# Will this change to a Trainium2 kernel pass its check?

The kernel runs 3 model parts in a row (electra, cnx2, lstm) on the 8 cores of one Trainium2 chip. It is written with Tile and Bass and kept as a source tree under src/, which a build step joins into one file. The check builds it, runs it in the instruction-level simulator with the race detector on, and compares the outputs with a reference. The source before the change passes.

## The change

~~~diff
--- a/src/common/env.py
+++ b/src/common/env.py
@@ -19,6 +19,7 @@
     stream: Any = None
     ranks: dict = field(default_factory=dict)
     side: Any = None
+    pipes: dict = field(default_factory=dict)
     next_round: Any = None
     dram: dict = field(default_factory=dict)
     def tile(self, name):
--- /dev/null
+++ b/src/common/pipeline.py
@@ -0,0 +1,52 @@
+from collections import defaultdict
+from contextlib import contextmanager
+class Section:
+    def __init__(self, env, semaphores):
+        self.env, self.sems, self.counts = env, semaphores, dict.fromkeys(semaphores, 0)
+        self.touched = defaultdict(dict)
+        self.emptied, self.waited = {}, {}
+    def _wait(self, engine, after):
+        queue = getattr(self.env.nc, engine)
+        for sem, value in after:
+            if self.waited.get((engine, id(sem)), 0) < value and sem is not self.sems[engine]:
+                queue.wait_ge(sem, value)
+                self.waited[engine, id(sem)] = value
+    def _signal(self, engine, inst):
+        self.counts[engine] += 1
+        inst.then_inc(self.sems[engine], 1)
+        return self.sems[engine], self.counts[engine]
+    def _touch(self, engine, tiles):
+        for t in tiles:
+            self.touched[engine][t.name] = t
+    def fill(self, ps, matmuls, tiles, signal=True, after=()):
+        self._wait("tensor", [*after, *self.emptied.pop(ps.name, ())])
+        for out, lhsT, rhs, start, stop in matmuls:
+            inst = self.env.nc.tensor.matmul(out, lhsT=lhsT, rhs=rhs, start=start, stop=stop)
+        self._touch("tensor", [ps, *tiles])
+        return self._signal("tensor", inst) if signal else None
+    def run(self, engine, thunk, tiles, after=(), empties=(), signal=True):
+        self._wait(engine, after)
+        inst = thunk()
+        self._touch(engine, [*tiles, *empties])
+        if not signal:
+            return None
+        token = self._signal(engine, inst)
+        for ps in empties:
+            self.emptied.setdefault(ps.name, []).append(token)
+        return token
+    def done(self):
+        return {(self.sems[e], self.counts[e]): [t[:] for t in tiles.values()] for e, tiles in self.touched.items()}
+class Pipeline:
+    def __init__(self, env, name):
+        self.env, self.name = env, name
+        self.sems = {engine: env.tc.alloc_semaphore(f"{name}_{engine}") for engine in ("tensor", "scalar", "vector")}
+    @contextmanager
+    def section(self, name):
+        done = {}
+        with self.env.tc.tile_critical(name=f"{self.name}_{name}", done=done):
+            section = Section(self.env, self.sems)
+            yield section
+            done |= section.done()
+def accumulate(out, pairs):
+    return [(out, lhsT, rhs, k == 0, k == len(pairs) - 1) for k, (lhsT, rhs) in enumerate(pairs)]
+
--- a/src/lstm/recur.py
+++ b/src/lstm/recur.py
@@ -1,10 +1,11 @@
 from src.common.env import ACT, ALU
 from src.lstm.config import BANKS, GATES, GROUPS, KT, SEQ, WIDE, XK, slot
-def share(env, i):
-    hT = env.tile("l_hT")[:, i % 2, :]
-    env.nc.vector.transpose(hT, env.tile("l_h")[:])
+def share_first(env):
+    env.nc.vector.transpose(env.tile("l_hT")[:, 0, :], env.tile("l_h")[:])
+    send(env, 0)
+def send(env, i):
     out = env.tile("l_trail")[:, i].rearrange("p q b s -> p q (b s)")
-    env.exchange.gather(out, hT, "R (q u) c -> S (R u) q c", sizes={"u": 16})
+    env.exchange.gather(out, env.tile("l_hT")[:, i % 2, :], "R (q u) c -> S (R u) q c", sizes={"u": 16})
 def spots(ps):
     return [(ps[SEQ * j : SEQ * (j + 1)], slice(WIDE * j, WIDE * (j + 1))) for j in range(GROUPS)]
 def drive(env, i):
@@ -17,18 +18,21 @@
             nc.tensor.matmul(out, lhsT=x[:, k, i * SEQ : (i + 1) * SEQ], rhs=w_in[:, k, :, cols], start=False, stop=False)
     return ps
 def step(env, i, ps):
-    nc, trail, back = env.nc, env.tile("l_trail"), env.tile("l_back")
+    nc, trail, back, i_slot = env.nc, env.tile("l_trail"), env.tile("l_back"), i
+    act, gc, tmp, h, hT = (env.tile(f"l_{n}") for n in ("act", "gc", "tmp", "h", "hT"))
+    matmuls = []
     for kt in range(KT):
         q, b = slot(kt)
-        for out, cols in spots(ps):
-            nc.tensor.matmul(out, lhsT=trail[:, i, q, b, :], rhs=back[:, kt, :, cols], start=False, stop=kt == KT - 1)
-    act, gc, tmp, h = env.tile("l_act"), env.tile("l_gc"), env.tile("l_tmp"), env.tile("l_h")
-    nc.scalar.activation(act[:, 0:2], ps[:, 0:2], ACT.Sigmoid)
-    nc.scalar.activation(gc[:, 0], ps[:, 2], ACT.Tanh)
-    nc.scalar.activation(act[:, 2], ps[:, 3], ACT.Sigmoid)
-    nc.vector.tensor_tensor(tmp[:, 0:2], act[:, 0:2], gc[:], ALU.mult)
-    nc.vector.tensor_tensor(gc[:, 1], tmp[:, 0], tmp[:, 1], ALU.add)
-    nc.scalar.activation(tmp[:, 2], gc[:, 1], ACT.Tanh)
-    nc.vector.tensor_tensor(h[:, :WIDE], act[:, 2], tmp[:, 2], ALU.mult)
-    share(env, i + 1)
+        matmuls += [(out, trail[:, i_slot, q, b, :], back[:, kt, :, cols], False, kt == KT - 1) for out, cols in spots(ps)]
+    with env.pipes["chain"].section(f"step_{i}") as s:
+        full = s.fill(ps, matmuls, [trail, back])
+        s.run("scalar", lambda: nc.scalar.activation(act[:, 0:2], ps[:, 0:2], ACT.Sigmoid), [act], [full], signal=False)
+        gate = s.run("scalar", lambda: nc.scalar.activation(gc[:, 0], ps[:, 2], ACT.Tanh), [gc], signal=True)
+        s.run("scalar", lambda: nc.scalar.activation(act[:, 2], ps[:, 3], ACT.Sigmoid), [act], empties=[ps])
+        s.run("vector", lambda: nc.vector.tensor_tensor(tmp[:, 0:2], act[:, 0:2], gc[:], ALU.mult), [act, gc, tmp], [gate], signal=False)
+        cell = s.run("vector", lambda: nc.vector.tensor_tensor(gc[:, 1], tmp[:, 0], tmp[:, 1], ALU.add), [tmp, gc])
+        squash = s.run("scalar", lambda: nc.scalar.activation(tmp[:, 2], gc[:, 1], ACT.Tanh), [gc, tmp], [cell])
+        s.run("vector", lambda: nc.vector.tensor_tensor(h[:, :WIDE], act[:, 2], tmp[:, 2], ALU.mult), [act, tmp, h], [squash], signal=False)
+        s.run("vector", lambda: nc.vector.transpose(hT[:, (i + 1) % 2, :], h[:]), [h, hT])
+    send(env, i + 1)
 
--- a/src/schedule.py
+++ b/src/schedule.py
@@ -7,6 +7,7 @@
 from src.common.arena import Arena
 from src.common.env import BF16
 from src.common.exchange import Exchange
+from src.common.pipeline import Pipeline
 from src.common.stream import LIMIT, Stream
 from src.common.warm import warm
 from src.common.weave import Side
@@ -48,13 +49,14 @@
 def next_round(env):
     env.exchange.close()
     open_second_round(env)
-    l_recur.share(env, 0)
+    l_recur.share_first(env)
 def run(env, stack):
     nc, tc = env.nc, env.tc
     env.arena = Arena(tc, stack, settle(PLAN), ORDER)
     print("SBUF bytes per partition:", env.arena.used)
     env.exchange, env.stream, env.side = Exchange(env), Stream(env), Side()
     env.next_round = lambda: next_round(env)
+    env.pipes = {name: Pipeline(env, name) for name in ("chain", "side")}
     with tc.manual_schedule():
         e_load.first(env)
         consts.make(env)
~~~

## Review

Nothing has been printed yet apart from the change, which moves the LSTM step into a critical section with hand-placed semaphores. The question for this call is how src/lstm/recur.py sets up drive, step and their callers' tiles before the change.

~~~text
$ cat -n src/lstm/recur.py | sed -n '1,60p'
1	from src.common.env import ACT, ALU
2	from src.lstm.config import BANKS, GATES, GROUPS, KT, SEQ, WIDE, XK, slot
3	def share(env, i):
4	    hT = env.tile("l_hT")[:, i % 2, :]
5	    env.nc.vector.transpose(hT, env.tile("l_h")[:])
6	    out = env.tile("l_trail")[:, i].rearrange("p q b s -> p q (b s)")
7	    env.exchange.gather(out, hT, "R (q u) c -> S (R u) q c", sizes={"u": 16})
8	def spots(ps):
9	    return [(ps[SEQ * j : SEQ * (j + 1)], slice(WIDE * j, WIDE * (j + 1))) for j in range(GROUPS)]
10	def drive(env, i):
11	    nc, x, w_in, b_in = env.nc, env.tile("l_x"), env.tile("l_in"), env.tile("l_bin")
12	    ps = env.arena.turn(BANKS["gates"], [128, GATES, WIDE], name="gates")
13	    for out, cols in spots(ps):
14	        nc.tensor.matmul(out, lhsT=env.tile("ones")[0:1, :SEQ], rhs=b_in[:, :, cols], start=True, stop=False)
15	    for k in range(XK):
16	        for out, cols in spots(ps):
17	            nc.tensor.matmul(out, lhsT=x[:, k, i * SEQ : (i + 1) * SEQ], rhs=w_in[:, k, :, cols], start=False, stop=False)
18	    return ps
19	def step(env, i, ps):
20	    nc, trail, back = env.nc, env.tile("l_trail"), env.tile("l_back")
21	    for kt in range(KT):
22	        q, b = slot(kt)
23	        for out, cols in spots(ps):
24	            nc.tensor.matmul(out, lhsT=trail[:, i, q, b, :], rhs=back[:, kt, :, cols], start=False, stop=kt == KT - 1)
25	    act, gc, tmp, h = env.tile("l_act"), env.tile("l_gc"), env.tile("l_tmp"), env.tile("l_h")
26	    nc.scalar.activation(act[:, 0:2], ps[:, 0:2], ACT.Sigmoid)
27	    nc.scalar.activation(gc[:, 0], ps[:, 2], ACT.Tanh)
28	    nc.scalar.activation(act[:, 2], ps[:, 3], ACT.Sigmoid)
29	    nc.vector.tensor_tensor(tmp[:, 0:2], act[:, 0:2], gc[:], ALU.mult)
30	    nc.vector.tensor_tensor(gc[:, 1], tmp[:, 0], tmp[:, 1], ALU.add)
31	    nc.scalar.activation(tmp[:, 2], gc[:, 1], ACT.Tanh)
32	    nc.vector.tensor_tensor(h[:, :WIDE], act[:, 2], tmp[:, 2], ALU.mult)
33	    share(env, i + 1)
~~~

The lines showed that drive writes the gates tile with start=True matmuls for the bias and accumulates onto it, and step finishes it; no section and no hand-placed wait stands in these lines. Hazards opened: Section counts restart at zero on semaphores shared by sections, gates and trail readiness at entry, and same-engine vector reads without waits. Where do lib/concourse and docs define the tile_critical contract?

~~~text
$ grep -rnE 'tile_critical|alloc_semaphore\(' lib/concourse
(library or docs, not printed)
~~~

The earlier lines showed the step's tiles but no caller of drive or step. Which lines of src call drive, step and share, use the gates bank or the l_ tiles, and already use critical sections or semaphores?

~~~text
$ grep -rnE 'l_recur|recur\.|tile_critical|semaphore|"gates"|l_hT|l_gc|l_h"|l_trail|\.side\b' src
src/electra/chain.py:17:    side = env.side
src/cnx2/chain.py:17:        env.side.go(name, quanta)
src/cnx2/chain.py:20:    env.side.add("electra emit a", e_emit.emit(env, FIRST))
src/cnx2/chain.py:45:    env.side.finish("electra emit a")
src/cnx2/plan.py:35:    "c_y": ([128, CT, OWN], BF16, "c_fold_1", "l_recur"),
src/cnx2/plan.py:36:    "c_rows": ([OWN, C], BF16, "c_emit", "l_recur"),
src/schedule.py:20:from src.lstm import recur as l_recur
src/schedule.py:26:LATE = {"e_attend_b": "c_up_0", "e_rows_b": "c_emit", "e_emit_a": "c_fold_1", "e_emit_b": "l_recur", "c_emit_": "l_recur"}
src/schedule.py:46:    names = ["l_xin", "l_trail", "l_rows", *(f"l_{t}_{i}" for i in range(len(CHUNKS)) for t in ("all_stats", "hin", "hall"))]
src/schedule.py:51:    l_recur.share(env, 0)
src/schedule.py:56:    env.exchange, env.stream, env.side = Exchange(env), Stream(env), Side()
src/schedule.py:71:        env.side.add("lstm prepare", l_load.prepare(env))
src/common/stream.py:11:        self.rings = [[env.tc.alloc_semaphore(f"stream_{k}_{n}") for n in range(RING)] for k in range(2)]
src/common/stream.py:20:        with self.env.tc.tile_critical(name=f"stream_{self.turn}", done=done):
src/lstm/recur.py:4:    hT = env.tile("l_hT")[:, i % 2, :]
src/lstm/recur.py:5:    env.nc.vector.transpose(hT, env.tile("l_h")[:])
src/lstm/recur.py:6:    out = env.tile("l_trail")[:, i].rearrange("p q b s -> p q (b s)")
src/lstm/recur.py:12:    ps = env.arena.turn(BANKS["gates"], [128, GATES, WIDE], name="gates")
src/lstm/recur.py:20:    nc, trail, back = env.nc, env.tile("l_trail"), env.tile("l_back")
src/lstm/recur.py:25:    act, gc, tmp, h = env.tile("l_act"), env.tile("l_gc"), env.tile("l_tmp"), env.tile("l_h")
src/lstm/chain.py:8:    side, projection = env.side, tail.Projection(env)
src/lstm/chain.py:19:    ps = recur.drive(env, 0)
src/lstm/chain.py:21:        recur.step(env, i, ps)
src/lstm/chain.py:24:            ps = recur.drive(env, i + 1)
src/lstm/config.py:22:BANKS = {"prepare": (5, 6), "gates": (0, 1), "proj": (2, 3), "flip": (4,), "up": (5,), "down": (6,)}
src/lstm/tail.py:23:            nc.tensor.matmul(out, lhsT=env.tile("l_trail")[:, i + 1, q, b, :], rhs=env.tile("l_wo")[:, kt, :], start=False, stop=kt == KT - 1)
src/lstm/plan.py:7:    "l_xin": ([128, 8, XK, 48], BF16, "c_fold_1", "l_recur"),
src/lstm/plan.py:8:    "l_x": ([128, XK, 384], BF16, "c_fold_1", "l_recur"),
src/lstm/plan.py:9:    "l_in": ([128, XK, GATES, OWN], BF16, "c_load", "l_recur"),
src/lstm/plan.py:11:    "l_back": ([128, KT, GATES, OWN], BF16, "c_load", "l_recur"),
src/lstm/plan.py:12:    "l_bin": ([1, GATES, OWN], BF16, "c_load", "l_recur"),
src/lstm/plan.py:21:    "l_gc": ([128, 2, WIDE], F32, "c_load", "l_recur"),
src/lstm/plan.py:22:    "l_h": ([128, 64], BF16, "c_load", "l_recur"),
src/lstm/plan.py:23:    "l_hT": ([128, 2, 64], BF16, "c_load", "l_recur"),
src/lstm/plan.py:24:    "l_trail": ([128, STEPS + 1, 8, 2, SEQ], BF16, "c_fold_1", "l_tail"),
src/lstm/plan.py:25:    "l_act": ([128, 3, WIDE], F32, "l_recur", "l_recur"),
src/lstm/plan.py:26:    "l_tmp": ([128, 3, WIDE], F32, "l_recur", "l_recur"),
src/lstm/plan.py:32:        f"l_z_{i}": ([n, OWN], F32, "l_recur", "l_tail"),
src/lstm/plan.py:33:        f"l_stats_{i}": ([n, 6], F32, "l_recur", "l_tail"),
src/lstm/plan.py:35:        f"l_small_{i}": ([n, 4], F32, "l_recur", "l_tail"),
(49 lines in all)
~~~

The two greps showed tile_critical declared at tile_rust.pyi line 849 and alloc_semaphore at line 734; src/common/stream.py lines 11 to 20 already combine semaphores with done=, and src/lstm/chain.py lines 19 to 24 alternate step and drive. What does the tile_critical contract say about entry waits, done values and semaphore resets?

~~~text
$ cat -n lib/concourse/tile_rust.pyi | sed -n '846,925p'
(library or docs, not printed)
~~~

The stub at lines 849 to 855 gave only the signature of tile_critical, so entry waits, done values and resets stay unanswered. Which docs lines describe the critical body's boundary, done=, the semaphore count across sections, and reads after writes on one engine?

~~~text
$ grep -rnE 'tile_critical|done=|same engine|own engine|in order.*engine|same-engine|semaphores? .*(clear|reset|zero)|(clear|reset|zero)s? .*semaphore' docs
(library or docs, not printed)
~~~

The grep pointed to 02-tile.md lines 118 to 175 for section rules and to 02-vector-engine.md lines 325 to 355 for consecutive vector instructions; section values count from the entry, so the restarting Section counts match. Which waits must the body place itself, even within one engine, and what does done= release?

~~~text
$ cat -n docs/trainium-docs/programming-models/02-tile.md | sed -n '116,178p'
(library or docs, not printed)
~~~

The page answered: with done=, Tile orders the body's instructions behind previous accesses to their operand tensors and counts listed semaphores from the entry, while accesses inside a body are the kernel's to order, even on one engine. One open hazard is l_tmp: the unsignalled multiply writes it and the add reads it, both on vector. What do lines 318 to 375 say about such pairs?

~~~text
$ cat -n docs/trainium-docs/engines/02-vector-engine.md | sed -n '318,375p'
(library or docs, not printed)
~~~

Lines 323 to 357 showed stale reads, measured on trn2 with relaxed ordering, in two cases of consecutive vector instructions without a semaphore; the drain does not make such a read safe, and raw Bass code has to place the semaphore itself. The hang rule concerns pairs whose first instruction takes two SBUF tensors with unlike start quadrants. Section counts are closed, same-engine pairs are open. Which library lines show how the race detector treats accesses on one engine?

~~~text
$ grep -rnE '(race|detector).*(same.engine|own engine|one engine|program order|in.order|read.after.write|RAW)|(same.engine|one engine|program order|read.after.write|RAW\b).*(race|detector)|(strict|relaxed)_ordering|same_engine' lib/concourse
(library or docs, not printed)
~~~

The result did not show the detector's treatment of one engine; its two hits, tile_rust.pyi line 423 and tile_autobufs.py line 1568, concern pools and numbering. Which docs lines say what the race detector reports or misses, including two consecutive accesses on one engine?

~~~text
$ grep -rnE '[Rr]ace detector|detect_race|race_detect' docs
(library or docs, not printed)
~~~

The grep pointed to 04-gpsimd-engine.md line 145, where the detector reports an unwaited pair in raw code, and to 02-psum.md line 206, where it checks bank and quadrant across engines. Is the pair around line 145 one of two instructions on one engine, and does it extend to vector?

~~~text
$ cat -n docs/trainium-docs/engines/04-gpsimd-engine.md | sed -n '128,150p'
(library or docs, not printed)
~~~

Lines 133 to 145 showed the reported pair is two GpSimd instructions on one engine; they did not extend it to vector, so that hazard stays open. Hazards on gates memory reuse and on trail arrival also remain. How do the src/common lines allocate bank tiles, and how does gather read l_hT and order its arrival?

~~~text
$ grep -rnE 'alloc|pool|def turn|def gather|release|wait|_inc|remote|enter_context|\.gather|handshake|collective|transfer' src/common
src/common/arena.py:32:        self.sbuf = stack.enter_context(tc.tile_pool(name="arena", bufs=1))
src/common/arena.py:33:        self.psum = stack.enter_context(tc.tile_pool(name="banks", bufs=1, space=bass.MemoryType.PSUM))
src/common/arena.py:50:    def turn(self, banks, shape, dtype=F32, name="turn"):
src/common/stream.py:11:        self.rings = [[env.tc.alloc_semaphore(f"stream_{k}_{n}") for n in range(RING)] for k in range(2)]
src/common/stream.py:23:                    nc.sync.wait_ge(ring[over % RING], 16 * (over // RING + 1))
src/common/stream.py:25:                nc.sync.dma_start(out=out, in_=in_).then_inc(ring[n % RING], 16)
src/common/vectors.py:17:def turn(env, name, banks):
src/common/exchange.py:8:        self.round = self.stack.enter_context(self.env.tc.collective(replica_groups=GROUPS, shared_outs=landings, sems=sems, stream=stream))
src/common/exchange.py:17:            total += self.round.remote_dma_broadcast_einops(out, in_, remote_sem=sem, **pattern)
src/common/exchange.py:18:        self.round.wait_inc(sem, total, acquire=[landing])
src/common/exchange.py:19:    def gather(self, out, in_, pattern, landing=None, **how):
~~~

The lines showed arena tiles come from tile pools, arena.py lines 32 to 33, and exchange.py line 18 acquires the landing through wait_inc; the choice of banks in turn was not shown. One unsettled hazard is the multiply and add on l_tmp. Which lib lines describe race detection between accesses on one engine?

~~~text
$ grep -rnE 'class .*Race|RaceDetect|race_detect|detect_race|PsumBankConflict|[Ss]ame.engine|in-order engine|own.engine.*wait|engine.*(retire|complete)s? in.order' lib/concourse
(library or docs, not printed)
~~~

The last grep showed race_detector.pyi and its exception classes, but no line on two accesses by one engine, so the l_tmp pair stays open and is weighed on the pages read. The turn body in arena.py and the rest of gather were not read either. Does the check report the unwaited vector pairs as a race?

## Verdict

1. The change moves the matmuls, gates and transpose of step into a tile_critical section with done=; recur.py lines 20 to 33 were ordinary Tile code before. 2. Tile then placed a semaphore for each data dependency, also within one engine (02-vector-engine.md line 325). Between the instructions of the body it places none (02-tile.md line 118). 3. Section counts restart at zero on shared semaphores. Lines 147 and 157 close this: values count from entry, and increments wait for the previous section. 4. Listed values are tensor 1, scalar 3, vector 2, matching the signalled instructions, and every body tile is touched. Cross-engine order holds through full, gate, cell and squash. 5. Waits for earlier work on gates and l_trail come from Tile (line 153), with the landing acquired at exchange.py line 18. Bank choice in turn and the rest of gather were not read; both stay open with low weight. 6. The weightiest risk is on vector: the multiply writes tmp[:, 0:2] unsignalled and the add reads it next; the multiply into h is unsignalled and the transpose reads it next. _wait even skips an engine's own semaphore. Line 325 leaves that semaphore to raw Bass code, and 04-gpsimd-engine.md line 145 says the detector reports an unwaited pair on GpSimd, whose second instruction reads partitions that a different Q7 core wrote in the first. That it reports an unwaited pair on vector was not shown, so this hazard is open, but likely fires as a data race.

Forecast: data race.

## The check

~~~text
tile_stack_electra_cnx2_lstm.py: 37 modules, 1315 lines
E   concourse.bass_interp.WorkerRaceCondition: Worker process crashed during simulation: 1 (exit code 1), 2 (exit code 1), 3 (exit code 1), 4 (exit code 1), 5 (exit code 1), 6 (exit code 1), 7 (exit code 1), 8 (exit code 1)
E   Worker 1 raised bass_rust.RaceCondition: Single-core race (core 0)
E   READ(l_tmp_2001) without proper synchronization with prior op WRITE(l_tmp_2001) which is DVE instruction #187, but this READ is only synchronized with DVE instructions through #186.
E   Prior Instruction I-2057 : DVE TensorTensor wait:S[DVE_88]>=179 out=[dt.float32@l_tmp_2001_set:[[144, 128], [1, 96]]] in=[dt.float32@l_act_2000_set:[[144, 128], [1, 96]], dt.float32@l_gc_1955_set:[[96, 128], [1, 96]]] op=AluOpType.mult  layer=timed_kernel
E   Current Instruction I-2058 : DVE TensorTensor out=[dt.float32@l_gc_1955_set+48:[[96, 128], [1, 48]]] in=[dt.float32@l_tmp_2001_set:[[144, 128], [1, 48]], dt.float32@l_tmp_2001_set+48:[[144, 128], [1, 48]]] op=AluOpType.add  update:S[chain_vector]++1 layer=timed_kernel
E   Prior WRITE AP: PhysicalAccessPattern(ap=[[144, 128], [1, 96]], offset=0, dtype=dt.float32, dynamic_ap_info=None, memref='l_tmp_2001', memsetref='l_tmp_2001_set', shape_register=None, bass_ap=None)
E   Current READ AP: PhysicalAccessPattern(ap=[[144, 128], [1, 48]], offset=0, dtype=dt.float32, dynamic_ap_info=None, memref='l_tmp_2001', memsetref='l_tmp_2001_set', shape_register=None, bass_ap=None)
E   Shadow view of prior WRITE:1748
E   Shadow view of current READ:1749
E   Prior Instruction Traceback:
E     File "test_sim_stack_electra_cnx2_lstm.py", line 1161, in test_tile_stack_electra_cnx2_lstm
E       _rtest()
E     File "test_sim_stack_electra_cnx2_lstm.py", line 867, in test_tile_stack_electra_cnx2_lstm
E       _ret = tile_stack_electra_cnx2_lstm_kernel(tc, ins, outs)
E     File "src/main.py:8, in tile_stack_electra_cnx2_lstm_kernel
E       schedule__run(common_env__Env(tc=tc, nc=tc.nc, ins=ins, outs=outs), stack)
E     File "src/schedule.py:74, in schedule__run
E       lstm_chain__run(env)
E     File "src/lstm/chain.py:21, in lstm_chain__run
E       lstm_recur__step(env, i, ps)
E     File "src/lstm/recur.py:32, in lstm_recur__step
E       s.run("vector", lambda: nc.vector.tensor_tensor(tmp[:, 0:2], act[:, 0:2], gc[:], common_env__ALU.mult), [act, gc, tmp], [gate], signal=False)
E     File "src/common/pipeline.py:29, in run
E       inst = thunk()
E     File "src/lstm/recur.py:32, in <lambda>
E       s.run("vector", lambda: nc.vector.tensor_tensor(tmp[:, 0:2], act[:, 0:2], gc[:], common_env__ALU.mult), [act, gc, tmp], [gate], signal=False)
E   Current Instruction Traceback:
E     File "test_sim_stack_electra_cnx2_lstm.py", line 1161, in test_tile_stack_electra_cnx2_lstm
E       _rtest()
E     File "test_sim_stack_electra_cnx2_lstm.py", line 867, in test_tile_stack_electra_cnx2_lstm
E       _ret = tile_stack_electra_cnx2_lstm_kernel(tc, ins, outs)
E     File "src/main.py:8, in tile_stack_electra_cnx2_lstm_kernel
E       schedule__run(common_env__Env(tc=tc, nc=tc.nc, ins=ins, outs=outs), stack)
E     File "src/schedule.py:74, in schedule__run
E       lstm_chain__run(env)
E     File "src/lstm/chain.py:21, in lstm_chain__run
E       lstm_recur__step(env, i, ps)
E     File "src/lstm/recur.py:33, in lstm_recur__step
E       cell = s.run("vector", lambda: nc.vector.tensor_tensor(gc[:, 1], tmp[:, 0], tmp[:, 1], common_env__ALU.add), [tmp, gc])
E     File "src/common/pipeline.py:29, in run
...
E     File "src/lstm/recur.py:33, in <lambda>
E       cell = s.run("vector", lambda: nc.vector.tensor_tensor(gc[:, 1], tmp[:, 0], tmp[:, 1], common_env__ALU.add), [tmp, gc])
E   caused by RuntimeError: in instruction I-2058: OpDebugInfo(OpDebugInfoData { op_name: None, tensorizer_id: None, filename: Some("tile_stack_electra_cnx2_lstm.py"), lineno: Some(1078), bass_funcname: Some("lstm_recur__step.<locals>.<lambda>"), kernel_name: Some("test_tile_stack_electra_cnx2_lstm:timed_kernel"), 
E   (The other workers' errors are in this exception's `raised`, and on stderr.)
1 failed
~~~

## Finding the cause

The check answered yes: on core 0 the add read l_tmp while synchronized with DVE only through #186, and the multiply is #187. Hence the unwaited vector pair is reported as a race. Which further vector or scalar pairs in the changed step read a tile that the preceding instruction of the same engine wrote?

~~~text
$ cat -n src/lstm/recur.py | sed -n '20,38p'
20	def step(env, i, ps):
21	    nc, trail, back, i_slot = env.nc, env.tile("l_trail"), env.tile("l_back"), i
22	    act, gc, tmp, h, hT = (env.tile(f"l_{n}") for n in ("act", "gc", "tmp", "h", "hT"))
23	    matmuls = []
24	    for kt in range(KT):
25	        q, b = slot(kt)
26	        matmuls += [(out, trail[:, i_slot, q, b, :], back[:, kt, :, cols], False, kt == KT - 1) for out, cols in spots(ps)]
27	    with env.pipes["chain"].section(f"step_{i}") as s:
28	        full = s.fill(ps, matmuls, [trail, back])
29	        s.run("scalar", lambda: nc.scalar.activation(act[:, 0:2], ps[:, 0:2], ACT.Sigmoid), [act], [full], signal=False)
30	        gate = s.run("scalar", lambda: nc.scalar.activation(gc[:, 0], ps[:, 2], ACT.Tanh), [gc], signal=True)
31	        s.run("scalar", lambda: nc.scalar.activation(act[:, 2], ps[:, 3], ACT.Sigmoid), [act], empties=[ps])
32	        s.run("vector", lambda: nc.vector.tensor_tensor(tmp[:, 0:2], act[:, 0:2], gc[:], ALU.mult), [act, gc, tmp], [gate], signal=False)
33	        cell = s.run("vector", lambda: nc.vector.tensor_tensor(gc[:, 1], tmp[:, 0], tmp[:, 1], ALU.add), [tmp, gc])
34	        squash = s.run("scalar", lambda: nc.scalar.activation(tmp[:, 2], gc[:, 1], ACT.Tanh), [gc, tmp], [cell])
35	        s.run("vector", lambda: nc.vector.tensor_tensor(h[:, :WIDE], act[:, 2], tmp[:, 2], ALU.mult), [act, tmp, h], [squash], signal=False)
36	        s.run("vector", lambda: nc.vector.transpose(hT[:, (i + 1) % 2, :], h[:]), [h, hT])
37	    send(env, i + 1)
~~~

The check output named recur.py lines 32 and 33 through pipeline.py line 29, and src/ now holds the changed kernel. Which line of the Section class drops a wait on the engine's own semaphore, and how would a token of the same engine be handled there?

~~~text
$ cat -n src/common/pipeline.py | sed -n '1,40p'
1	from collections import defaultdict
2	from contextlib import contextmanager
3	class Section:
4	    def __init__(self, env, semaphores):
5	        self.env, self.sems, self.counts = env, semaphores, dict.fromkeys(semaphores, 0)
6	        self.touched = defaultdict(dict)
7	        self.emptied, self.waited = {}, {}
8	    def _wait(self, engine, after):
9	        queue = getattr(self.env.nc, engine)
10	        for sem, value in after:
11	            if self.waited.get((engine, id(sem)), 0) < value and sem is not self.sems[engine]:
12	                queue.wait_ge(sem, value)
13	                self.waited[engine, id(sem)] = value
14	    def _signal(self, engine, inst):
15	        self.counts[engine] += 1
16	        inst.then_inc(self.sems[engine], 1)
17	        return self.sems[engine], self.counts[engine]
18	    def _touch(self, engine, tiles):
19	        for t in tiles:
20	            self.touched[engine][t.name] = t
21	    def fill(self, ps, matmuls, tiles, signal=True, after=()):
22	        self._wait("tensor", [*after, *self.emptied.pop(ps.name, ())])
23	        for out, lhsT, rhs, start, stop in matmuls:
24	            inst = self.env.nc.tensor.matmul(out, lhsT=lhsT, rhs=rhs, start=start, stop=stop)
25	        self._touch("tensor", [ps, *tiles])
26	        return self._signal("tensor", inst) if signal else None
27	    def run(self, engine, thunk, tiles, after=(), empties=(), signal=True):
28	        self._wait(engine, after)
29	        inst = thunk()
30	        self._touch(engine, [*tiles, *empties])
31	        if not signal:
32	            return None
33	        token = self._signal(engine, inst)
34	        for ps in empties:
35	            self.emptied.setdefault(ps.name, []).append(token)
36	        return token
37	    def done(self):
38	        return {(self.sems[e], self.counts[e]): [t[:] for t in tiles.values()] for e, tiles in self.touched.items()}
39	class Pipeline:
40	    def __init__(self, env, name):
~~~

The step lines showed two such pairs: l_tmp between recur.py lines 32 and 33, and l_h between lines 35 and 36; pipeline.py line 11 drops a wait on the engine's own semaphore. Does the kernel pass once both writers signal, both readers wait and that exclusion is removed?

The message names a read of l_tmp by DVE instruction I-2058, the add of recur.py line 33, unsynchronized with its write by I-2057, the multiply of line 32, which is DVE instruction #187 while the read is ordered only through #186. A section with done= leaves ordering inside its body to the kernel, even within one engine. The change gave line 32 signal=False and line 33 no token, so the add does not wait for the multiply. Lines 35 and 36 repeat this on l_h: the transpose reads h straight after the unsignalled multiply. Tokens alone would not cure it, because pipeline.py line 11 skips a wait whose semaphore is the engine's own. The try therefore lets both writers signal and both readers wait, and removes the exclusion.

~~~diff
--- a/src/common/pipeline.py
+++ b/src/common/pipeline.py
@@ -8,7 +8,7 @@
     def _wait(self, engine, after):
         queue = getattr(self.env.nc, engine)
         for sem, value in after:
-            if self.waited.get((engine, id(sem)), 0) < value and sem is not self.sems[engine]:
+            if self.waited.get((engine, id(sem)), 0) < value:
                 queue.wait_ge(sem, value)
                 self.waited[engine, id(sem)] = value
     def _signal(self, engine, inst):
--- a/src/lstm/recur.py
+++ b/src/lstm/recur.py
@@ -29,10 +29,10 @@
         s.run("scalar", lambda: nc.scalar.activation(act[:, 0:2], ps[:, 0:2], ACT.Sigmoid), [act], [full], signal=False)
         gate = s.run("scalar", lambda: nc.scalar.activation(gc[:, 0], ps[:, 2], ACT.Tanh), [gc], signal=True)
         s.run("scalar", lambda: nc.scalar.activation(act[:, 2], ps[:, 3], ACT.Sigmoid), [act], empties=[ps])
-        s.run("vector", lambda: nc.vector.tensor_tensor(tmp[:, 0:2], act[:, 0:2], gc[:], ALU.mult), [act, gc, tmp], [gate], signal=False)
-        cell = s.run("vector", lambda: nc.vector.tensor_tensor(gc[:, 1], tmp[:, 0], tmp[:, 1], ALU.add), [tmp, gc])
+        prod = s.run("vector", lambda: nc.vector.tensor_tensor(tmp[:, 0:2], act[:, 0:2], gc[:], ALU.mult), [act, gc, tmp], [gate])
+        cell = s.run("vector", lambda: nc.vector.tensor_tensor(gc[:, 1], tmp[:, 0], tmp[:, 1], ALU.add), [tmp, gc], [prod])
         squash = s.run("scalar", lambda: nc.scalar.activation(tmp[:, 2], gc[:, 1], ACT.Tanh), [gc, tmp], [cell])
-        s.run("vector", lambda: nc.vector.tensor_tensor(h[:, :WIDE], act[:, 2], tmp[:, 2], ALU.mult), [act, tmp, h], [squash], signal=False)
-        s.run("vector", lambda: nc.vector.transpose(hT[:, (i + 1) % 2, :], h[:]), [h, hT])
+        fresh = s.run("vector", lambda: nc.vector.tensor_tensor(h[:, :WIDE], act[:, 2], tmp[:, 2], ALU.mult), [act, tmp, h], [squash])
+        s.run("vector", lambda: nc.vector.transpose(hT[:, (i + 1) % 2, :], h[:]), [h, hT], [fresh])
     send(env, i + 1)
 
~~~

The check likely passes: vector then signals four times per section, at values 1 to 4, the add waits for 1, the scalar Tanh for 2 and the transpose for 3, and done lists 4. The races on l_tmp and l_h likely both vanish, and no wait precedes its increment on the same engine.

~~~text
tile_stack_electra_cnx2_lstm.py: 37 modules, 1315 lines
Relative error of output 0 in the simulator: 2.749e-03
Relative error of output 1 in the simulator: 4.247e-03
Relative error of output 2 in the simulator: 5.148e-03
1 passed
~~~

The fix was run again with one part left out at a time (lines of the changed kernel):
- src/common/pipeline.py:11: needed; without it: E   concourse.bass_interp.WorkerRaceCondition: Worker process crashed during simulation: 1 (exit code 1), 2 (exit code 1), 3 (exit code 1), 4 (exit code 1), 5 (exit code 1), 6 (exit code 1), 7 (exit c
- src/lstm/recur.py:32: needed; without it: E   concourse.bass_interp.WorkerRaceCondition: Worker process crashed during simulation: 2 (exit code 1), 3 (exit code 1), 4 (exit code 1), 5 (exit code 1), 6 (exit code 1), 7 (exit code 1), 8 (exit c
- src/lstm/recur.py:35: needed; without it: E   concourse.bass_interp.WorkerRaceCondition: Worker process crashed during simulation: 1 (exit code 1), 2 (exit code 1), 3 (exit code 1), 4 (exit code 1), 5 (exit code 1), 6 (exit code 1), 7 (exit c

## Why

In `src/lstm/recur.py`, the multiply at line 32 wrote `l_tmp` without a signal and the add at line 33 read it without a token, both on vector inside a `tile_critical` section. Between the instructions of such a body Tile places no waits, even on one engine (02-tile.md). The check reported a `RaceCondition`: the read was synchronized with DVE only through #186, the write being #187. Lines 35 and 36 repeated this form on `l_h`, and line 11 of `src/common/pipeline.py` skipped any wait on an engine's own semaphore. The patched kernel passed; each run lacking one of its three parts ended in a `WorkerRaceCondition`, whose shortened message names no tile. In these runs, the check failed with either vector pair unwaited inside the section, and passed with both as ordinary Tile code or with both waits placed.

Read before the verdict: src/lstm/recur.py:1-60, lib/concourse/tile_rust.pyi:846-925, docs/trainium-docs/programming-models/02-tile.md:116-178, docs/trainium-docs/engines/02-vector-engine.md:318-375, docs/trainium-docs/engines/04-gpsimd-engine.md:128-150.
